# Will this change to a Trainium2 kernel pass its check?

The kernel runs 3 model parts in a row (wan, longf, mobilellm) on the 8 cores of one Trainium2 chip. It is written with Tile and Bass and kept as a source tree under src/, which a build step joins into one file. The check builds it, runs it in the instruction-level simulator with the race detector on, and compares the outputs with a reference. The source before the change passes.

## The change

~~~diff
--- a/src/common/rows.py
+++ b/src/common/rows.py
@@ -2,7 +2,9 @@
 OWN = 80
 def turn_rows(kit, s, dsts, src, banks, ready):
     pe = s.pe
-    for j, dst in enumerate(dsts):
+    for j in range(len(ready)):
+        dst, at = (dsts[j], 0) if len(dsts) > 1 else (dsts[0], 3 * j)
+        out = dst[:, at:at + 3, :]
         p = kit.bank16(banks[j])[:, 0:3 * OWN]
         pe.after(s.dve, ready[j])
         for f in range(3):
@@ -10,7 +12,7 @@
         line = s.act if j % 2 else s.dve
         line.after(pe, pe.did(last))
         view = p.rearrange("p (a b) -> p a b", a=3)
-        line.did(line.engine.activation(dst[:], view, ACT.Copy) if line is s.act else line.engine.tensor_copy(dst[:], view))
+        line.did(line.engine.activation(out, view, ACT.Copy) if line is s.act else line.engine.tensor_copy(out, view))
         s.finish(line, dst, kit.ps[banks[j] // 2])
 def wide_block(src, at, rows=128):
     return src[0:rows, at:at + 128]
--- a/src/longf/rows.py
+++ b/src/longf/rows.py
@@ -110,7 +110,7 @@
         rsqrt(s, st[:, 19:20], st[:, 18:19], "eps6", 1.0 / 1152)
         dve.after(act)
         ready = [dve.did(nc.vector.tensor_scalar(out=sb["m_y"][:, cut], in0=sb["y1"][:, cut], scalar1=st[:, 19:20], scalar2=None, op0=ALU.mult)) for cut in (slice(0, 384), slice(384, 768))]
-        turn_rows(kit, s, [sb["m_ys0"], sb["m_ys1"]], sb["m_y"], (2, 3), ready)
+        turn_rows(kit, s, [sb["m_ys"]], sb["m_y"], (2, 3), ready)
         s.finish(dve, sb["y1"], sb["l_z"], sb["l_x1"], sb["l_gm"], sb["l_bm"], sb["l_stat"], sb["m_y"], kit.ps[0])
         s.finish(act, sb["l_sq"], sb["eps5"], sb["eps6"], sb["y1"])
         s.finish(pe, sb["l_hid"], sb["ident"], sb["ones_sq"], sb["l_brow"], sb["m_y"], sb["heat"], kit.ps[2])
--- a/src/mobilellm/attention.py
+++ b/src/mobilellm/attention.py
@@ -22,10 +22,11 @@
     nc, sb = kit.nc, kit.sb
     with section(kit, "mobilellm projections") as s:
         pe, dve, act = s.pe, s.dve, s.act
-        warm(kit, s, 7, 28)
+        warm(kit, s, 7, 24)
+        copied = []
         for f in range(6):
-            dve.did(nc.vector.tensor_copy(sb["m_xt"][:, f, :, :], token_major(sb[f"m_yt{f // 3}"][:])[:, f % 3, :, :]))
-        pe.after(dve)
+            line, dst, src = (dve, act)[f % 2], sb["m_xt"][:, f, :, :], token_major(sb["m_yt"][:])[:, f, :, :]
+            copied.append((line, line.did(nc.scalar.activation(dst, src, ACT.Copy) if line is act else nc.vector.tensor_copy(dst, src))))
         x = sb["m_xt"][:].rearrange("p f r u -> p f (r u)")
         free, ends = {}, []
         turns = (("m_qa", 0, 128), ("m_k", 256, 128), ("m_qb", 128, 64))
@@ -41,6 +42,8 @@
                 pe.after(dve, free[i - 2])
             at = C.FIRST + 128 * i
             for k in range(C.KT):
+                if i == 0 and k < 6:
+                    pe.after(*copied[k])
                 last = nc.tensor.matmul(p, lhsT=x[:, k % 6, at:at + 128], rhs=sb["m_wqkv"][:, k, :], start=k == 0, stop=k == C.KT - 1)
             act.after(pe, pe.did(last))
             n = act.did(nc.scalar.activation(sb["m_v"][:, i, :], p[:, 256:320], ACT.Copy))
@@ -59,8 +62,8 @@
             else:
                 dve.did(nc.vector.tensor_scalar(out=sb[name][:], in0=src, scalar1=C.SCALE, scalar2=None, op0=ALU.mult))
             s.finish(line, sb[name], kit.ps[(4 + j) // 2])
-        s.finish(dve, sb["m_ra"], sb["m_rb"], sb["m_rot"], sb["m_cos2"], sb["m_sin2"], sb["m_yt0"], sb["m_yt1"], sb["m_xt"], kit.ps[0])
-        s.finish(act, sb["m_v"], kit.ps[0])
+        s.finish(dve, sb["m_ra"], sb["m_rb"], sb["m_rot"], sb["m_cos2"], sb["m_sin2"], sb["m_yt"], sb["m_xt"], kit.ps[0])
+        s.finish(act, sb["m_v"], kit.ps[0], sb["m_yt"], sb["m_xt"])
         s.finish(pe, sb["m_xt"], sb["m_wqkv"], sb["m_rot"], sb["ident"], sb["heat"], kit.ps[3])
 def unit(kit, n):
     sb, (i, h) = kit.sb, divmod(n, 3)
--- a/src/mobilellm/config.py
+++ b/src/mobilellm/config.py
@@ -9,15 +9,15 @@
     ("m_wqkv", [128, KT, 320], BF, "l_up", "m_qkv"), ("m_wffn", [128, KT, 768], BF, "l_out", "m_up"),
     ("m_cos", [128, 4, 32], BF, "l_o", "l_up"), ("m_sin", [128, 4, 32], BF, "l_o", "l_up"),
     ("m_cos2", [128, 4, 64], BF, "l_up", "m_qkv"), ("m_sin2", [128, 4, 64], BF, "l_up", "m_qkv"),
-    ("m_y", [OWN, 768], BF, "l_down", "l_down"), *((f"m_ys{j}", [128, 3, OWN], BF, "l_down", "m_in") for j in range(2)), *((f"m_yt{j}", [128, 8, 3, OWN], BF, "l_down", "m_qkv") for j in range(2)),
+    ("m_y", [OWN, 768], BF, "l_down", "l_down"), ("m_ys", [128, 6, OWN], BF, "l_down", "m_in"), ("m_yt", [128, 8, 6, OWN], BF, "l_down", "m_qkv"),
     ("m_xt", [128, 6, 8, OWN], BF, "m_qkv", "m_qkv"),
     ("m_ra", [128, 2, 256], BF, "m_qkv", "m_qkv"), ("m_rb", [128, 2, 256], BF, "m_qkv", "m_qkv"), ("m_rot", [128, 4, 6, 64], BF, "m_qkv", "m_qkv"),
     ("m_qa", [128, T], BF, "m_qkv", "m_attn"), ("m_qb", [64, T], BF, "m_qkv", "m_attn"), ("m_k", [128, T], BF, "m_qkv", "m_attn"),
     ("m_v", [128, 4, 64], BF, "m_qkv", "m_attn"),
     ("m_mix", [128, 2, 640], BF, "l_up", "m_o"), ("m_mix_all", [128, 16 * OWN + 48], BF, "m_attn", "m_o"),
-    ("m_x1", [OWN, D], F32, "m_o", "m_out"), ("m_sq", [OWN, D], BF, "m_o", "m_o"), ("m_h", [OWN, D], BF, "m_o", "m_o"), *((f"m_hs{j}", [128, 3, OWN], BF, "m_o", "m_up") for j in range(3)),
-    *((f"m_ht{j}", [128, 8, 3, OWN], BF, "m_o", "m_up") for j in range(3)), ("m_sg", [128, 3, T], BF, "m_up", "m_up"), ("m_hid", [128, 3, T], BF, "m_up", "m_down"),
-    *((f"m_part{j}", [128, 3, 640], BF, "m_down", "m_out") for j in range(3)), *((f"m_part_all{j}", [128, 24 * OWN + 48], BF, "m_down", "m_out") for j in range(3)),
+    ("m_x1", [OWN, D], F32, "m_o", "m_out"), ("m_sq", [OWN, D], BF, "m_o", "m_o"), ("m_h", [OWN, D], BF, "m_o", "m_o"), ("m_hs", [128, KT, OWN], BF, "m_o", "m_up"),
+    ("m_ht", [128, 8, KT, OWN], BF, "m_o", "m_up"), ("m_sg", [128, 3, T], BF, "m_up", "m_up"), ("m_hid", [128, 3, T], BF, "m_up", "m_down"),
+    *((f"m_part{j}", [128, 8, 3, OWN], BF, "m_down", "m_out") for j in range(3)), *((f"m_part_all{j}", [128, 24 * OWN + 48], BF, "m_down", "m_out") for j in range(3)),
     *((f"y2_{c}", [OWN, 384], BF, "m_out", "m_out") for c in range(3)), *((f"y2_all{c}", [OWN, 8, 384], BF, "m_out", "m_out") for c in range(3)),
 ]
 def loads(kit):
--- a/src/mobilellm/enter.py
+++ b/src/mobilellm/enter.py
@@ -16,7 +16,7 @@
         s.finish(s.dve, sb["m_cos"], sb["m_sin"], sb["m_cos2"], sb["m_sin2"], sb["m_mix"])
 def spread(kit):
     flat = lambda x, dims: x[:].rearrange(f"{dims} f u -> {dims} (f u)")
-    gather(kit, [(flat(kit.sb[f"m_yt{j}"], "p r"), flat(kit.sb[f"m_ys{j}"], "p")) for j in range(2)], "R p f -> S p R f")
+    gather(kit, [(flat(kit.sb["m_yt"], "p r"), flat(kit.sb["m_ys"], "p"))], "R p f -> S p R f")
 def fold_attention(kit):
     sb = kit.sb
     with section(kit, "mobilellm gain a") as s:
--- a/src/mobilellm/rows.py
+++ b/src/mobilellm/rows.py
@@ -36,18 +36,18 @@
         rsqrt(s, st[:, 4:5], st[:, 3:4], "eps6", 1.0 / C.D)
         dve.after(act)
         ready = [dve.did(nc.vector.tensor_scalar(out=sb["m_h"][:, cut(c)], in0=sb["m_x1"][:, cut(c)], scalar1=st[:, 4:5], scalar2=None, op0=ALU.mult)) for c in range(3)]
-        turn_rows(kit, s, [sb[f"m_hs{j}"] for j in range(3)], sb["m_h"], (3, 4, 5), ready)
+        turn_rows(kit, s, [sb["m_hs"]], sb["m_h"], (3, 4, 5), ready)
         s.finish(dve, sb["m_x1"], sb["y1"], sb["l_stat"], sb["m_h"], kit.ps[0], kit.ps[1])
         s.finish(act, sb["m_sq"], sb["m_x1"], sb["eps6"])
         s.finish(pe, sb["m_mix_all"], sb["m_h"], sb["ident"], sb["heat"], kit.ps[3])
     flat = lambda x, dims: x[:].rearrange(f"{dims} f u -> {dims} (f u)")
-    gather(kit, [(flat(sb[f"m_ht{j}"], "p r"), flat(sb[f"m_hs{j}"], "p")) for j in range(3)], "R p f -> S p R f")
+    gather(kit, [(flat(sb["m_ht"], "p r"), flat(sb["m_hs"], "p"))], "R p f -> S p R f")
 def up(kit):
     nc, sb = kit.nc, kit.sb
     with section(kit, "mobilellm up") as s:
         pe, dve, act = s.pe, s.dve, s.act
         freed = {}
-        warm(kit, s, 4, 24)
+        warm(kit, s, 4, 20)
         for m in range(3):
             banks = [kit.bank(2 * (m % 2) + a) for a in range(2)]
             if m >= 2:
@@ -55,8 +55,8 @@
             for a in range(2):
                 for lo, hi in ((0, 32), (32, 512)):
                     for k in range(C.KT):
-                        w, x = sb["m_wffn"][:, k, 384 * a + 128 * m:384 * a + 128 * m + 128], sb[f"m_ht{k // 3}"]
-                        rhs = x[:, 1, k % 3, 48:80] if hi == 32 else x[:, 2:8, k % 3, :]
+                        w, x = sb["m_wffn"][:, k, 384 * a + 128 * m:384 * a + 128 * m + 128], sb["m_ht"]
+                        rhs = x[:, 1, k, 48:80] if hi == 32 else x[:, 2:8, k, :]
                         last = nc.tensor.matmul(banks[a][:, lo:hi], lhsT=w, rhs=rhs, start=k == 0, stop=k == C.KT - 1)
                 n = pe.did(last)
                 if a == 0:
@@ -66,12 +66,12 @@
             dve.after(act)
             freed[m] = dve.did(nc.vector.tensor_tensor(out=sb["m_hid"][:, m, :], in0=banks[1], in1=sb["m_sg"][:, m, :], op=ALU.mult))
         s.finish(dve, sb["m_hid"], sb["m_sg"], kit.ps[0], kit.ps[1])
-        s.finish(pe, sb["heat"], kit.ps[2], sb["ident"], sb["m_wffn"], *(sb[f"m_ht{j}"] for j in range(3)))
+        s.finish(pe, sb["heat"], kit.ps[2], sb["ident"], sb["m_wffn"], sb["m_ht"])
 def down(kit):
     nc, sb = kit.nc, kit.sb
     with section(kit, "mobilellm down") as s:
         pe, dve, act = s.pe, s.dve, s.act
-        zeroed = {j: s.pool.did(nc.gpsimd.memset(sb[f"m_part{j}"][:, :, 0:C.FIRST], 0.0)) for j in range(3)}
+        zeroed = {j: s.pool.did(nc.gpsimd.memset(sb[f"m_part{j}"][:, 0:2, :, :], 0.0)) for j in range(3)}
         for j in range(3):
             pad(s, s.pool, sb[f"m_part_all{j}"])
         w = [s.weights(f"m_down{i}") for i in range(2)]
@@ -82,9 +82,11 @@
                 pe.after(*freed[m - 4])
             for k in range(3):
                 last = nc.tensor.matmul(p, lhsT=w[k // 2][:, k % 2, 128 * m:128 * m + 128], rhs=sb["m_hid"][:, k, :], start=k == 0, stop=k == 2)
-            line, out = (act, dve)[m % 2], sb[f"m_part{m // 3}"][:, m % 3, C.FIRST:]
+            line, out = (act, dve)[m % 2], sb[f"m_part{m // 3}"][:, :, m % 3, :]
             line.after(pe, pe.did(last))
-            freed[m] = (line, line.did(nc.scalar.activation(out, p, ACT.Copy) if line is act else nc.vector.tensor_copy(out, p)))
+            line.after(s.pool, zeroed[m // 3])
+            for dst, src in ((out[:, 1, 48:80], p[:, 0:32]), (out[:, 2:8, :], p[:, 32:512].rearrange("p (r u) -> p r u", u=OWN))):
+                freed[m] = (line, line.did(nc.scalar.activation(dst, src, ACT.Copy) if line is act else nc.vector.tensor_copy(dst, src)))
             s.finish(line, sb[f"m_part{m // 3}"], n=freed[m][1])
         for j in range(3):
             s.finish(s.pool, sb[f"m_part{j}"], n=zeroed[j])
@@ -93,8 +95,8 @@
         s.finish(act, kit.ps[2], kit.ps[3])
         s.finish(dve, kit.ps[2], kit.ps[3])
         s.finish(pe, sb["m_hid"])
-    dst = [sb[f"m_part_all{j}"][:, 0:24 * OWN].rearrange("p (r m u) -> p r m u", r=8, u=OWN) for j in range(3)]
-    scatter(kit, [(dst[j], sb[f"m_part{j}"][:]) for j in range(3)], "R p m (S u) -> S p R m u")
+    dst = [sb[f"m_part_all{j}"][:, 0:24 * OWN].rearrange("p (r f) -> p r f", r=8) for j in range(3)]
+    scatter(kit, [(dst[j], sb[f"m_part{j}"][:].rearrange("p s m u -> p s (m u)")) for j in range(3)], "R p S f -> S p R f")
 def total(kit):
     nc, sb = kit.nc, kit.sb
     with section(kit, "mobilellm total") as s:
--- a/src/schedule.py
+++ b/src/schedule.py
@@ -37,19 +37,19 @@
     nc = kit.nc
     consts.build(kit)
     begin(kit)
-    mod.first(kit)
+    norm.measure(kit)
     small_loads(kit)
-    nc.scalar.preload_act_table_set(EXP_SET)
     norm.run(kit)
     norm.rope_tables(kit)
     qkv.queries(kit)
     qkv.keys(kit)
     qkv.values(kit)
+    mod.second(kit)
     qkv.turned_keys(kit)
     qkv.turned_queries(kit)
     late_loads(kit)
+    mod.spread(kit)
     w_attention.run(kit)
-    mod.spread(kit)
     output.run(kit)
     query.run(kit)
     cross.run(kit)
--- a/src/wan/config.py
+++ b/src/wan/config.py
@@ -18,8 +18,8 @@
     ("cond_row", [1, 384], BF, "w_mod", "w_mod"), ("cond", [128, 3], BF, "w_mod", "w_attn"),
     ("vec_rows", [90, 128], BF, "w_mod", "w_mod"), ("vecs", [128, 90], F32, "w_mod", "w_up"),
     ("mod_a", [128, 12], F32, "w_mod", "w_mod"), ("mod_a_row", [12, 128], F32, "w_mod", "w_ln"), ("mod_a_rows", [12, 8, 128], F32, "w_mod", "w_ln"),
-    ("mod_b", [128, 24], F32, "w_qkv", "w_qkv"), ("mod_b_row", [24, 128], F32, "w_qkv", "w_attn"), ("mod_b_rows", [24, 8, 128], F32, "w_qkv", "w_mix"),
-    ("gate_rows", [12, 2, 128], BF, "w_mix", "w_o"),
+    ("mod_b", [128, 24], F32, "w_qkv", "w_qkv"), ("mod_b_row", [24, 128], F32, "w_qkv", "w_attn"), ("mod_b_rows", [24, 8, 128], F32, "w_qkv", "w_attn"),
+    ("gate_rows", [12, 2, 128], BF, "w_qkv", "w_attn"),
     ("mod", [128, 72], F32, "w_mod", "w_co"),
     ("mem", [128, D], BF, "w_mod", "w_qkv"), ("mem_t", [128, KT, 128], BF, "w_qkv", "w_qkv"),
     ("mk", [128, G], BF, "w_qkv", "w_qkv"), ("memkv", [128, 6, 128], BF, "w_qkv", "w_attn"),
@@ -41,7 +41,7 @@
     ("prob", [128, 3, 1024], BF, "w_attn", "m_attn"), ("prob_t", [128, 3, 1024], BF, "w_attn", "m_attn"),
     ("diag", [128, 3, 128], BF, "w_attn", "m_attn"), ("att_stat", [128, 16], F32, "w_attn", "m_attn"),
     *((f"mix{h}", [128, 8, 64], BF, "w_attn", "w_mix") for h in range(3)), *((f"mix_all{h}", [128, 8, 64], BF, "w_attn", "w_o") for h in range(3)),
-    ("x_own", [128, D], BF, "w_qkv", "w_o"), ("gate2", [128, D], BF, "w_mix", "w_o"), ("gate5", [128, D], BF, "w_mix", "w_down"),
+    ("x_own", [128, D], BF, "w_qkv", "w_o"), ("gate2", [128, D], BF, "w_attn", "w_o"), ("gate5", [128, D], BF, "w_attn", "w_down"),
     ("x1", [128, D], F32, "w_o", "w_co"), ("x1_b", [128, D], BF, "w_o", "w_o"), *((f"x1_t{c}", [128, 4, 128], BF, "w_o", "w_cq") for c in range(3)),
     ("q2", [128, D], BF, "w_cq", "w_cq"), *((f"q2_t{c}", [128, 4, 128], BF, "w_cq", "w_cross") for c in range(3)), ("cq", [128, 4], F32, "w_cq", "w_cross"),
     ("p2", [128, H, 256], BF, "w_cross", "w_cross"), ("p2_t", [128, 2 * H, 128], BF, "w_cross", "w_cross"),
--- a/src/wan/mod.py
+++ b/src/wan/mod.py
@@ -34,27 +34,29 @@
             out = psum[:, n * t:n * t + n]
             last = kit.nc.tensor.matmul(out, lhsT=rows[:, 2 * g + t, :], rhs=kit.sb["ident_f"][0:n, 0:n], start=g == 0, stop=g == 3)
     return s.pe.did(last)
-def first(kit):
-    nc, sb = kit.nc, kit.sb
-    with section(kit, "wan modulation a") as s:
-        pe, dve, act = s.pe, s.dve, s.act
-        cond, vecs = kit.bank(7)[:, 0:3], kit.bank16(6)[:, 0:90]
-        for k in range(3):
-            last = nc.tensor.matmul(cond[:, k:k + 1], lhsT=sb["cond_row"][0:1, k * 128:k * 128 + 128], rhs=sb["ones_sq"][0:1, 0:1], start=True, stop=True)
-        act.after(pe, pe.did(last))
-        act.did(nc.scalar.activation(sb["cond"][:], cond, ACT.Silu))
-        pe.did(nc.tensor.transpose(vecs, sb["vec_rows"][:, :], sb["ident"][0:90, 0:90]))
-        dve.after(pe)
-        dve.did(nc.vector.tensor_copy(sb["vecs"][:], vecs))
-        s.finish(dve, sb["vecs"])
-        pe.after(act)
-        cols, rows = kit.bank(5)[:, 0:12], kit.bank(4)[0:12, 0:128]
-        partial(kit, s, ["w_mod_a0", "w_mod_a1"], 2, 12, cols)
-        rows_out(kit, s, sb["mod_a"][:], cols, sb["mod_a_row"][:], rows)
-        s.finish(dve, sb["mod_a"], sb["mod_a_row"], kit.ps[3], kit.ps[2])
-        s.finish(pe, sb["cond_row"], sb["vec_rows"], sb["cond"], sb["ident"], sb["ident_f"], sb["ones_sq"])
-        s.finish(act, kit.ps[3])
-    gather(kit, [(sb["mod_a_rows"][:], sb["mod_a_row"][:])], "R p f -> S p R f")
+def vectors(kit, s):
+    nc, sb, (pe, dve, act) = kit.nc, kit.sb, (s.pe, s.dve, s.act)
+    cond, vecs = kit.bank(7)[:, 0:3], kit.bank16(6)[:, 0:90]
+    for k in range(3):
+        last = nc.tensor.matmul(cond[:, k:k + 1], lhsT=sb["cond_row"][0:1, k * 128:k * 128 + 128], rhs=sb["ones_sq"][0:1, 0:1], start=True, stop=True)
+    act.after(pe, pe.did(last))
+    act.did(nc.scalar.activation(sb["cond"][:], cond, ACT.Silu))
+    s.finish(act, kit.ps[3])
+    pe.did(nc.tensor.transpose(vecs, sb["vec_rows"][:, :], sb["ident"][0:90, 0:90]))
+    dve.after(pe)
+    dve.did(nc.vector.tensor_copy(sb["vecs"][:], vecs))
+    s.finish(dve, sb["vecs"], kit.ps[3])
+    pe.after(act)
+    s.finish(pe, sb["cond_row"], sb["vec_rows"], sb["ident"], sb["ones_sq"])
+def first(kit, s):
+    sb = kit.sb
+    cols, rows = kit.bank(5)[:, 0:12], kit.bank(4)[0:12, 0:128]
+    partial(kit, s, ["w_mod_a0", "w_mod_a1"], 2, 12, cols)
+    rows_out(kit, s, sb["mod_a"][:], cols, sb["mod_a_row"][:], rows)
+    s.finish(s.dve, sb["mod_a"], sb["mod_a_row"], kit.ps[2])
+    s.finish(s.pe, sb["cond"], sb["ident_f"])
+def spread_first(kit):
+    gather(kit, [(kit.sb["mod_a_rows"][:], kit.sb["mod_a_row"][:])], "R p f -> S p R f")
 def apply_first(kit, s, psum):
     nc, sb = kit.nc, kit.sb
     add_up(kit, s, sb["mod_a_rows"], psum)
--- a/src/wan/norm.py
+++ b/src/wan/norm.py
@@ -1,9 +1,8 @@
-from src.common.base import ACT, ALU
+from src.common.base import ACT, ALU, EXP_SET
 from src.common.lines import section
 from src.common.norms import moments, normalize, rsqrt, stats
 from src.common.warm import warm
-from src.wan import config as C
-from src.wan.mod import apply_first
+from src.wan import config as C, mod
 from src.wan.tokens import half
 def load(kit, s, piece, engine, pid):
     x = kit.sb[f"x_half{piece}"]
@@ -11,76 +10,80 @@
 def load_rope(kit, s, engine, pid):
     for name in ("cos", "sin"):
         s.load("load_d", kit.sb[name], half(kit.sb[name], kit.ins[f"wan_{name}"], pid % 2, 0, 4), engine)
-def run(kit):
+def tile(kit, i):
+    return kit.sb[f"x_half{i // 2}"][:, i % 2, :]
+def measure(kit):
     nc, sb = kit.nc, kit.sb
-    with section(kit, "wan first norm") as s:
-        pe, dve, act = s.pe, s.dve, s.act
+    with section(kit, "wan modulation a, norm") as s:
+        act, dve = s.act, s.dve
         st = [sb["ln_stat"][:, 21 * i:21 * i + 21] for i in range(C.TILES)]
-        normal, turned, emptied = {}, {}, {}
-        tile = lambda i: sb[f"x_half{i // 2}"][:, i % 2, :]
-        def measure(i):
+        ends = {}
+        def look(i):
             for c in range(3):
-                stats(s, tile(i), st[i], c, 3)
+                stats(s, tile(kit, i), st[i], c, 3)
             moments(s, st[i], 3)
             act.after(dve)
             rsqrt(s, st[i][:, 20:21], st[i][:, 19:20], "eps6")
-        def divide(i, n):
-            dve.after(act, n)
-            normal[i] = normalize(s, tile(i), tile(i), st[i][:, 18:19], st[i][:, 20:21])
+            ends[i] = act.n
+        def divide(i):
+            dve.after(act, ends[i])
+            normalize(s, tile(kit, i), tile(kit, i), st[i][:, 18:19], st[i][:, 20:21])
+        mod.vectors(kit, s)
+        nc.scalar.preload_act_table_set(EXP_SET)
+        warm(kit, s, 2, 8)
+        look(0)
+        look(1)
+        divide(0)
+        divide(1)
+        s.finish(dve, sb["x_half0"])
+        mod.first(kit, s)
+        look(2)
+        look(3)
+        divide(2)
+        divide(3)
+        s.finish(dve, sb["x_half1"])
+        s.finish(act, sb["ln_stat"], sb["eps6"])
+        s.finish(s.pe, sb["heat"], kit.ps[1])
+    mod.spread_first(kit)
+def run(kit):
+    nc, sb = kit.nc, kit.sb
+    with section(kit, "wan norm turned") as s:
+        pe, dve, act = s.pe, s.dve, s.act
+        turned, emptied = {}, {}
         def turn(b, k):
             j = 12 * b + k
             p = kit.bank16(j % 4)[:, 0:256]
             if j >= 4:
                 pe.after(*emptied[j - 4])
             for a in range(2):
-                i = 2 * b + a
-                last = nc.tensor.transpose(p[:, a * 128:(a + 1) * 128], tile(i)[:, k * 128:(k + 1) * 128], sb["ident"][:])
+                last = nc.tensor.transpose(p[:, a * 128:(a + 1) * 128], tile(kit, 2 * b + a)[:, k * 128:(k + 1) * 128], sb["ident"][:])
             turned[j] = pe.did(last)
         def modulate(b, k):
             j = 12 * b + k
             p, out = kit.bank16(j % 4)[:, 0:256], sb[f"h_t{b}"][:, k, :]
             scale, shift = sb["mod"][:, 12 + k:13 + k], sb["mod"][:, k:k + 1]
-            line = (act, dve)[k % 2]
+            line = act if k % 3 == 0 else dve
             line.after(pe, turned[j])
             if line is dve:
                 n = dve.did(nc.vector.tensor_scalar(out=out, in0=p, scalar1=scale, scalar2=shift, op0=ALU.mult, op1=ALU.add))
             else:
                 n = act.did(nc.scalar.activation(out, p, ACT.Identity, scale=scale, bias=shift))
             emptied[j] = (line, n)
-            if k >= C.KT - 2:
+            if k >= C.KT - 3:
                 s.finish(line, sb[f"h_t{b}"])
-        measure(0)
-        a0 = act.n
-        measure(1)
-        divide(0, a0)
-        divide(1, act.n)
         warm(kit, s, 4, 8)
-        ready = apply_first(kit, s, kit.bank(7)[:, 0:24])
+        ready = mod.apply_first(kit, s, kit.bank(7)[:, 0:24])
         act.after(dve, ready)
-        pe.after(dve, normal[1])
-        for k in range(4):
+        dve.after(dve, ready)
+        for k in range(3):
             turn(0, k)
-        measure(2)
-        a2 = act.n
-        for k in range(C.KT):
-            modulate(0, k)
-            if k + 4 < C.KT:
-                turn(0, k + 4)
-            if k == 5:
-                measure(3)
-                a3 = act.n
-        divide(2, a2)
-        divide(3, a3)
-        pe.after(dve, normal[3])
-        for k in range(C.KT):
-            turn(1, k)
-            if k >= 3:
-                modulate(1, k - 3)
-        for k in range(C.KT - 3, C.KT):
-            modulate(1, k)
+        for j in range(24):
+            modulate(j // 12, j % 12)
+            if j + 3 < 24:
+                turn((j + 3) // 12, (j + 3) % 12)
         s.finish(pe, sb["x_half0"], sb["x_half1"], sb["ident"], sb["ident_f"], sb["mod_a_rows"], sb["heat"], kit.ps[2])
         s.finish(dve, sb["mod"], sb["vecs"], kit.ps[0], kit.ps[1], kit.ps[3])
-        s.finish(act, sb["ln_stat"], sb["eps6"], kit.ps[1], kit.ps[0])
+        s.finish(act, kit.ps[1], kit.ps[0])
 def rope_tables(kit):
     nc, sb = kit.nc, kit.sb
     with section(kit, "wan rotary tables") as s:
--- a/src/wan/qkv.py
+++ b/src/wan/qkv.py
@@ -2,7 +2,7 @@
 from src.common.exchange import gather, swap
 from src.common.lines import section
 from src.common.norms import rsqrt
-from src.wan import config as C, memkv, mod
+from src.wan import config as C, memkv
 from src.wan.bias import bias_row
 QUERIES, KEYS = 0, 1
 def project(kit, s, name, i, psum):
@@ -118,6 +118,5 @@
         s.finish(s.act, sb["memkv"], kit.ps[3])
         s.finish(s.dve, sb["diag8"], sb["diag_m"], sb["rstd"])
         s.finish(s.pe, sb["rot"], sb["mk"], sb["ident"])
-    mod.second(kit)
     memkv.share(kit)
 
~~~

## Review

The change merges tiles m_ys, m_yt, m_hs and m_ht, moves the first modulation into the norm section, moves the call of mod.second from src/wan/qkv.py to src/schedule.py, and moves mod.spread within src/schedule.py. Which files make up src/, so that the code behind sections, waits and tile lifetimes can be located?

~~~text
$ wc -l src/*
     1 src/NAME
   206 src/build.py
    53 src/common/arena.py
   119 src/common/attend.py
    27 src/common/base.py
    27 src/common/consts.py
    45 src/common/exchange.py
    73 src/common/lines.py
    15 src/common/norms.py
    21 src/common/rows.py
    54 src/common/stream.py
     3 src/common/warm.py
    59 src/longf/attention.py
    37 src/longf/config.py
    46 src/longf/enter.py
   118 src/longf/rows.py
     7 src/main.py
    88 src/mobilellm/attention.py
    46 src/mobilellm/config.py
    37 src/mobilellm/enter.py
   119 src/mobilellm/rows.py
   116 src/schedule.py
    26 src/wan/attention.py
    19 src/wan/bias.py
    77 src/wan/config.py
   102 src/wan/cross.py
    47 src/wan/cross_output.py
    89 src/wan/ffn.py
    48 src/wan/memkv.py
    94 src/wan/mod.py
    90 src/wan/norm.py
    27 src/wan/output.py
   122 src/wan/qkv.py
    31 src/wan/query.py
    25 src/wan/tokens.py
    37 src/wan/wide.py
  2151 total
~~~

The listing gave 36 entries; src/common/lines.py with 73 lines likely holds section, after, did and finish. Which semaphore operations do after, did and finish perform, and what does finish release for a tile?

~~~text
$ cat -n src/common/lines.py | sed -n '1,73p'
1	from contextlib import contextmanager
2	class Line:
3	    def __init__(self, engine, sem):
4	        self.engine, self.sem, self.n = engine, sem, 0
5	    def did(self, inst, by=1):
6	        inst.then_inc(self.sem, by)
7	        self.n += by
8	        return self.n
9	    def after(self, line, n=None):
10	        self.engine.wait_ge(line.sem, line.n if n is None else n)
11	class Section:
12	    def __init__(self, kit):
13	        nc, sem = kit.nc, kit.sems
14	        self.kit, self.done, self.loaded, self.read, self.groups = kit, {}, {}, {}, {}
15	        self.pe, self.dve, self.act = Line(nc.tensor, sem["pe"]), Line(nc.vector, sem["dve"]), Line(nc.scalar, sem["act"])
16	        self.pool, self.sp = Line(nc.gpsimd, sem["pool"]), Line(nc.sync, sem["sp"])
17	    def finish(self, line, *tensors, n=None):
18	        self.done.setdefault((line.sem, line.n if n is None else n), []).extend(t[:] for t in tensors)
19	    def load(self, group, tensor, parts, engine=None):
20	        engine = engine or self.kit.nc.sync
21	        sem = self.kit.sems[group]
22	        entry = self.groups.setdefault(group, [sem, 0, []])
23	        for dst, src in parts:
24	            engine.dma_start(out=dst, in_=src).then_inc(sem, 16)
25	            entry[1] += 16
26	        entry[2].append(tensor)
27	    def weights(self, name, line=None):
28	        stream = self.kit.stream
29	        slot = stream.slot(name)
30	        if slot in self.loaded:
31	            (line or self.pe).engine.wait_ge(stream.sems[slot], self.loaded[slot])
32	        return stream.get(name)
33	    def drop(self, name, line=None, n=None, hold=False):
34	        stream, line = self.kit.stream, line or self.pe
35	        self.read[stream.slot(name)] = (line, line.n if n is None else n)
36	        stream.release(name)
37	        if not hold:
38	            self.refill()
39	    def refill(self, line=None, n=None):
40	        stream = self.kit.stream
41	        if line:
42	            self.sp.after(line, n)
43	        while (slot := stream.free()) is not None:
44	            if slot in self.read:
45	                self.sp.after(*self.read[slot])
46	            self.loaded[slot] = stream.issue(self.loaded.get(slot, 0))
47	    def prefetch(self, count):
48	        stream = self.kit.stream
49	        for _ in range(count):
50	            slot = stream.free()
51	            self.loaded[slot] = stream.issue()
52	    def keep(self, *names):
53	        stream = self.kit.stream
54	        for name in names:
55	            self.read[stream.slot(name)] = (self.pe, self.pe.n)
56	    def close(self):
57	        stream = self.kit.stream
58	        for slot, (line, n) in self.read.items():
59	            if slot not in self.loaded:
60	                self.finish(line, stream.slots[slot], n=n)
61	        for line in (self.pe, self.dve, self.act, self.pool, self.sp):
62	            if line.n:
63	                self.done.setdefault((line.sem, line.n), [])
64	        for sem, n, tensors in self.groups.values():
65	            self.done.setdefault((sem, n), []).extend(t[:] for t in tensors)
66	        for slot, n in self.loaded.items():
67	            self.done.setdefault((stream.sems[slot], n), []).append(stream.slots[slot][:])
68	@contextmanager
69	def section(kit, name):
70	    s = Section(kit)
71	    with kit.tc.tile_critical(name=name, done=s.done):
72	        yield s
73	        s.close()
~~~

The listing gave src/common/arena.py 53 lines, which likely places the tiles in memory by their phase spans. How are tile addresses chosen, and what makes two tiles share bytes?

~~~text
$ cat -n src/common/arena.py | sed -n '1,53p'
1	from src.common.base import BF, F32, U8, nbytes
2	ARENA_BYTES = 206 * 1024
3	RING_SLOTS, SLOT_BYTES = 18, 6144
4	PAD = 64
5	FAR = 5
6	def round_up(n):
7	    return (n + PAD - 1) // PAD * PAD
8	def plan(rows, stages, base):
9	    for far in range(FAR, 0, -1):
10	        out = place(rows, stages, base, far)
11	        if not isinstance(out, str):
12	            return out
13	    raise AssertionError(out)
14	def place(rows, stages, base, far):
15	    at = {s: i for i, s in enumerate(stages)}
16	    size_of = lambda r: round_up(nbytes(r[1], r[2]))
17	    life = lambda r: at[r[4]] - at[r[3]] + 1
18	    todo = sorted(rows, key=lambda r: (life(r) < len(stages), -life(r) * size_of(r), r[0]))
19	    placed, out = [], {}
20	    for name, shape, dtype, first, last in todo:
21	        lo, hi, size = at[first], at[last], round_up(nbytes(shape, dtype))
22	        assert lo <= hi and name not in out, name
23	        best = None
24	        for offset in sorted({0, *(o + s for o, s, _, _ in placed), *(o - size for o, _, _, _ in placed)}):
25	            if offset < 0 or offset + size > base:
26	                continue
27	            gap = far
28	            for o, s, a, b in placed:
29	                if o < offset + size and offset < o + s:
30	                    gap = min(gap, a - hi if a > hi else lo - b)
31	            if gap > 0 and (best is None or gap > best[0]):
32	                best = (gap, offset)
33	        if not best:
34	            return f"{name}: no {size} bytes at {first}..{last}"
35	        placed.append((best[1], size, lo, hi))
36	        out[name] = (best[1], shape, dtype)
37	    return out
38	class Arena:
39	    def __init__(self, ctx, nc, rows, stages):
40	        region = ctx.enter_context(nc.sbuf_tensor("arena", [128, ARENA_BYTES], U8))
41	        base = nc.lookup_mloc(region).addr
42	        self.ring = [
43	            nc.alloc_sbuf_tensor_at(f"ring{i}", [128, SLOT_BYTES // 2], BF, offset=base + i * SLOT_BYTES)
44	            for i in range(RING_SLOTS)
45	        ]
46	        above = base + RING_SLOTS * SLOT_BYTES
47	        self.of = {
48	            name: nc.alloc_sbuf_tensor_at(name, list(shape), dtype, offset=above + offset)
49	            for name, (offset, shape, dtype) in plan(rows, stages, ARENA_BYTES - RING_SLOTS * SLOT_BYTES).items()
50	        }
51	        self.ps = [ctx.enter_context(nc.psum_tensor(f"ps{i}", [128, 1024], F32)) for i in range(4)]
52	    def __getitem__(self, name):
53	        return self.of[name]
~~~

lines.py showed did as then_inc, after as wait_ge at the current or given count, finish as tensors recorded by semaphore and count for a tile_critical. What do partial, rows_out and second in src/wan/mod.py read and write?

~~~text
$ cat -n src/wan/mod.py | sed -n '1,80p'
1	from src.common.base import ACT, ALU, BF
2	from src.common.exchange import gather
3	from src.common.lines import section
4	from src.wan import config as C
5	def load(kit, s):
6	    sb, ins, act = kit.sb, kit.ins, kit.nc.scalar
7	    s.load("load_a", sb["cond_row"], [(sb["cond_row"][:], ins["wan_cond"][:, :])], act)
8	    rows, blocks = sb["vec_rows"], lambda x: x.rearrange("(a b) -> a b", b=128)
9	    s.load("load_a", rows, [
10	        (rows[0:72, :], blocks(ins["wan_b_mod"][:])), (rows[72:89, :], blocks(ins["wan_b_up"][0:2176])),
11	        (rows[89:90, :], blocks(ins["wan_b_up"][2112:2240])),
12	    ], act)
13	def partial(kit, s, names, per, blocks, psum):
14	    views = [s.weights(n) for n in names]
15	    for b in range(blocks):
16	        for k in range(3):
17	            w = views[k // per][:, k % per, b * 128:b * 128 + 128]
18	            last = kit.nc.tensor.matmul(psum[:, b:b + 1], lhsT=w, rhs=kit.sb["cond"][:, k:k + 1], start=k == 0, stop=k == 2)
19	    s.pe.did(last)
20	    for n in names:
21	        s.drop(n)
22	def rows_out(kit, s, cols, psum, rows, psum_out):
23	    nc = kit.nc
24	    s.dve.after(s.pe)
25	    s.dve.did(nc.vector.tensor_copy(cols, psum))
26	    s.pe.after(s.dve)
27	    s.pe.did(nc.tensor.transpose(psum_out, cols, kit.sb["ident_f"][:]))
28	    s.dve.after(s.pe)
29	    s.dve.did(nc.vector.tensor_copy(rows, psum_out))
30	def add_up(kit, s, rows, psum):
31	    n = rows.shape[0]
32	    for t in range(2):
33	        for g in range(4):
34	            out = psum[:, n * t:n * t + n]
35	            last = kit.nc.tensor.matmul(out, lhsT=rows[:, 2 * g + t, :], rhs=kit.sb["ident_f"][0:n, 0:n], start=g == 0, stop=g == 3)
36	    return s.pe.did(last)
37	def first(kit):
38	    nc, sb = kit.nc, kit.sb
39	    with section(kit, "wan modulation a") as s:
40	        pe, dve, act = s.pe, s.dve, s.act
41	        cond, vecs = kit.bank(7)[:, 0:3], kit.bank16(6)[:, 0:90]
42	        for k in range(3):
43	            last = nc.tensor.matmul(cond[:, k:k + 1], lhsT=sb["cond_row"][0:1, k * 128:k * 128 + 128], rhs=sb["ones_sq"][0:1, 0:1], start=True, stop=True)
44	        act.after(pe, pe.did(last))
45	        act.did(nc.scalar.activation(sb["cond"][:], cond, ACT.Silu))
46	        pe.did(nc.tensor.transpose(vecs, sb["vec_rows"][:, :], sb["ident"][0:90, 0:90]))
47	        dve.after(pe)
48	        dve.did(nc.vector.tensor_copy(sb["vecs"][:], vecs))
49	        s.finish(dve, sb["vecs"])
50	        pe.after(act)
51	        cols, rows = kit.bank(5)[:, 0:12], kit.bank(4)[0:12, 0:128]
52	        partial(kit, s, ["w_mod_a0", "w_mod_a1"], 2, 12, cols)
53	        rows_out(kit, s, sb["mod_a"][:], cols, sb["mod_a_row"][:], rows)
54	        s.finish(dve, sb["mod_a"], sb["mod_a_row"], kit.ps[3], kit.ps[2])
55	        s.finish(pe, sb["cond_row"], sb["vec_rows"], sb["cond"], sb["ident"], sb["ident_f"], sb["ones_sq"])
56	        s.finish(act, kit.ps[3])
57	    gather(kit, [(sb["mod_a_rows"][:], sb["mod_a_row"][:])], "R p f -> S p R f")
58	def apply_first(kit, s, psum):
59	    nc, sb = kit.nc, kit.sb
60	    add_up(kit, s, sb["mod_a_rows"], psum)
61	    s.dve.after(s.pe)
62	    s.dve.did(nc.vector.tensor_tensor(out=sb["mod"][:, 0:24], in0=psum, in1=sb["vecs"][:, 0:24], op=ALU.add))
63	    s.dve.after(s.dve)
64	    return s.dve.did(nc.vector.tensor_scalar(out=sb["mod"][:, 12:24], in0=sb["mod"][:, 12:24], scalar1=1.0, scalar2=None, op0=ALU.add))
65	def second(kit):
66	    nc, sb = kit.nc, kit.sb
67	    with section(kit, "wan modulation b") as s:
68	        cols, rows = kit.bank(7)[:, 0:24], kit.bank(6)[0:24, 0:128]
69	        partial(kit, s, ["w_mod_b0", "w_mod_b1", "w_mod_b2"], 1, 24, cols)
70	        rows_out(kit, s, sb["mod_b"][:], cols, sb["mod_b_row"][:], rows)
71	        s.finish(s.dve, sb["mod_b"], sb["mod_b_row"], kit.ps[3])
72	        s.finish(s.pe, sb["cond"], sb["ident_f"])
73	    gather(kit, [(sb["mod_b_rows"][:], sb["mod_b_row"][:])], "R p f -> S p R f")
74	def spread(kit):
75	    nc, sb = kit.nc, kit.sb
76	    with section(kit, "wan modulation spread") as s:
77	        pe, dve = s.pe, s.dve
78	        psum = kit.bank(7)[:, 0:48]
79	        add_up(kit, s, sb["mod_b_rows"], psum)
80	        dve.after(pe)
~~~

arena.py places tiles by stage spans, so two tiles may share bytes when their spans do not overlap. Which stages and spans does src/wan/config.py give to gate_rows, mod_b_rows, gate2, gate5 and the tiles beside them?

~~~text
$ cat -n src/wan/config.py | sed -n '1,77p'
1	from src.common.base import BF, F32, ds
2	from src.common.stream import Load, block
3	T, D, H, MEM = 1024, 1536, 12, 256
4	KT, HEADS, G, TILES = 12, 3, 384, 4
5	SCALE = 0.088388348
6	HID = 2240
7	HT = 18
8	UP_BLOCKS = [(c, min(512, HID - c)) for c in range(0, HID, 512)]
9	HALF = D // 2
10	GROUPED = ("core_a", "core_b")
11	SPEC = {
12	    "wan_w_mod": (GROUPED, None), "wan_cond": (None, GROUPED), "wan_mem": ("hbm", None), "wan_w_up": (None, "hbm"), "wan_b_up": ("hbm",), "wan_w_down": ("hbm", None),
13	    **{f"wan_w_{n}": (None, GROUPED) for n in ("q", "k", "v", "ck", "cv")},
14	    **{f"wan_{n}": (GROUPED,) for n in ("b_q", "b_k", "b_v", "b_ck", "b_cv", "g_qn", "g_kn", "g_ckn")},
15	}
16	STAGES = ["w_mod", "w_ln", "w_qkv", "w_attn", "w_mix", "w_o", "w_cq", "w_cross", "w_co", "w_up", "w_down", "w_out"]
17	BUFFERS = [
18	    ("cond_row", [1, 384], BF, "w_mod", "w_mod"), ("cond", [128, 3], BF, "w_mod", "w_attn"),
19	    ("vec_rows", [90, 128], BF, "w_mod", "w_mod"), ("vecs", [128, 90], F32, "w_mod", "w_up"),
20	    ("mod_a", [128, 12], F32, "w_mod", "w_mod"), ("mod_a_row", [12, 128], F32, "w_mod", "w_ln"), ("mod_a_rows", [12, 8, 128], F32, "w_mod", "w_ln"),
21	    ("mod_b", [128, 24], F32, "w_qkv", "w_qkv"), ("mod_b_row", [24, 128], F32, "w_qkv", "w_attn"), ("mod_b_rows", [24, 8, 128], F32, "w_qkv", "w_mix"),
22	    ("gate_rows", [12, 2, 128], BF, "w_mix", "w_o"),
23	    ("mod", [128, 72], F32, "w_mod", "w_co"),
24	    ("mem", [128, D], BF, "w_mod", "w_qkv"), ("mem_t", [128, KT, 128], BF, "w_qkv", "w_qkv"),
25	    ("mk", [128, G], BF, "w_qkv", "w_qkv"), ("memkv", [128, 6, 128], BF, "w_qkv", "w_attn"),
26	    ("memkv_all", [128, 8, 6, 128], BF, "w_qkv", "w_cross"),
27	    ("brow", [128, D], BF, "w_qkv", "w_down"), ("brow_g", [128, 768], BF, "w_mod", "w_qkv"),
28	    ("g_q", [128, G], BF, "w_mod", "w_qkv"), ("g_k", [128, G], BF, "w_mod", "w_qkv"), ("g_ck", [128, G], BF, "w_mod", "w_qkv"),
29	    ("g_cq", [128, D], BF, "w_qkv", "w_cq"),
30	    *((f"x_half{j}", [128, 2, D], BF, "w_mod", "w_ln") for j in range(2)), ("ln_stat", [128, 84], F32, "w_ln", "w_ln"), *((f"h_t{b}", [128, KT, 256], BF, "w_ln", "w_qkv") for b in range(2)),
31	    ("cos", [128, TILES, 64], BF, "w_mod", "w_ln"), ("sin", [128, TILES, 64], BF, "w_mod", "w_ln"),
32	    ("cos2", [128, TILES, 64, 2], BF, "w_ln", "w_qkv"), ("sin2", [128, TILES, 64, 2], BF, "w_ln", "w_qkv"),
33	    ("raw", [128, 2, G], BF, "w_qkv", "w_qkv"), ("rope_a", [128, 2, G], BF, "w_qkv", "w_qkv"), ("rope_b", [128, 2, G], BF, "w_qkv", "w_qkv"),
34	    ("rot", [128, 2, TILES, G], BF, "w_qkv", "w_qkv"), ("square", [128, 512], BF, "w_qkv", "w_cq"),
35	    ("ssq", [128, 9], F32, "w_qkv", "w_qkv"), ("sum_row", [9, 128], F32, "w_qkv", "w_qkv"), ("sum_rows", [72, 128], F32, "w_qkv", "w_qkv"),
36	    ("rstd", [128, 9], F32, "w_qkv", "w_qkv"), ("stat", [128, 64], F32, "w_cross", "w_co"),
37	    ("diag8", [128, 8, 128], BF, "w_qkv", "w_qkv"), ("diag4", [128, 4, 128], BF, "w_cross", "w_cross"), ("diag_m", [128, 128], BF, "w_qkv", "w_qkv"),
38	    ("k_own", [128, HEADS, 512], BF, "w_qkv", "w_attn"), ("k_oth", [128, HEADS, 512], BF, "w_qkv", "w_attn"),
39	    ("v_own", [128, TILES, G], BF, "w_qkv", "w_attn"), ("v_oth", [128, TILES, G], BF, "w_qkv", "w_attn"),
40	    ("q_t", [128, HEADS, 512], BF, "w_qkv", "w_attn"),
41	    ("prob", [128, 3, 1024], BF, "w_attn", "m_attn"), ("prob_t", [128, 3, 1024], BF, "w_attn", "m_attn"),
42	    ("diag", [128, 3, 128], BF, "w_attn", "m_attn"), ("att_stat", [128, 16], F32, "w_attn", "m_attn"),
43	    *((f"mix{h}", [128, 8, 64], BF, "w_attn", "w_mix") for h in range(3)), *((f"mix_all{h}", [128, 8, 64], BF, "w_attn", "w_o") for h in range(3)),
44	    ("x_own", [128, D], BF, "w_qkv", "w_o"), ("gate2", [128, D], BF, "w_mix", "w_o"), ("gate5", [128, D], BF, "w_mix", "w_down"),
45	    ("x1", [128, D], F32, "w_o", "w_co"), ("x1_b", [128, D], BF, "w_o", "w_o"), *((f"x1_t{c}", [128, 4, 128], BF, "w_o", "w_cq") for c in range(3)),
46	    ("q2", [128, D], BF, "w_cq", "w_cq"), *((f"q2_t{c}", [128, 4, 128], BF, "w_cq", "w_cross") for c in range(3)), ("cq", [128, 4], F32, "w_cq", "w_cross"),
47	    ("p2", [128, H, 256], BF, "w_cross", "w_cross"), ("p2_t", [128, 2 * H, 128], BF, "w_cross", "w_cross"),
48	    *((f"cmix{c}", [128, 4, 128], BF, "w_cross", "w_co") for c in range(3)), ("x2", [128, D], F32, "w_co", "w_down"),
49	    ("x2_h", [128, D], BF, "w_co", "w_co"), *((f"h2{o}{c}", [128, 4, 128], BF, "w_co", "w_up") for c in range(3) for o in ("", "_oth")),
50	    ("hid", [128, HT, 256], BF, "w_up", "w_down"), ("x2g", [128, HALF], F32, "w_down", "w_down"),
51	    *((f"part{i}{o}", [128, HALF], BF, "w_down", "w_down") for i in range(2) for o in ("", "_oth")),
52	    *((f"y0_{h}", [128, HALF], BF, "w_down", "l_o") for h in ("lo", "hi")),
53	]
54	def loads(kit):
55	    ins, out = kit.ins, []
56	    rows = lambda src, k, n: src[k * 128:(k + n) * 128].rearrange("(k p) c -> p k c", p=128)
57	    def grouped(name):
58	        w = ins[f"wan_w_{name}"]
59	        return [block(f"w_{name}{i}", rows(w, 6 * i, 6), (6, G)) for i in range(2)]
60	    w_a, w_b = (ins["wan_w_mod"][:, ds(kit.pid_sp % 2 * n + at, n)] for at, n in ((0, D), (3072, 2 * D)))
61	    first = [block(f"w_mod_a{k // 2}", rows(w_a, k, n), (n, D)) for k, n in ((0, 2), (2, 1))]
62	    rest = [block(f"w_mod_b{k}", rows(w_b, k, 1), (1, 2 * D)) for k in range(3)]
63	    out += first + grouped("q") + grouped("k") + grouped("ck") + grouped("v") + grouped("cv") + rest
64	    w_o = ins["wan_w_o"][:, :].rearrange("(g h p) c -> p g h c", h=3, p=128)
65	    out += [block(f"w_o{i}", w_o[:, i % 2 * 2:i % 2 * 2 + 2, i // 2, :], (2, D)) for i in range(6)]
66	    for name in ("cq", "co"):
67	        out += [block(f"w_{name}{i}", rows(ins[f"wan_w_{name}"], 2 * i, 2), (2, D)) for i in range(6)]
68	    for b, (c, n) in enumerate(UP_BLOCKS):
69	        out += [block(f"w_up{b}_{i}", rows(ins["wan_w_up"], 6 * i, 6)[:, :, c:c + n], (6, n)) for i in range(2)]
70	    w = ins["wan_w_down"]
71	    for half in range(2):
72	        cols = slice(half * HALF, (half + 1) * HALF)
73	        out += [block(f"w_down{half}_{i}", rows(w, 4 * i, 4)[:, :, cols], (4, HALF)) for i in range(4)]
74	        last = lambda view, cols=cols: [(view[:, 0, :], w[2048:2176, cols]), (view[64:128, 1, :], w[2176:2240, cols])]
75	        out.append(Load(f"w_down{half}_4", (2, HALF), last))
76	    assert all(isinstance(x, Load) for x in out)
77	    return out
~~~

wan/config.py gives ln_stat the span w_ln and mod_a, cond_row and vec_rows the span w_mod, yet the changed measure uses ln_stat beside them. It orders the streamed weights as mod_a, q, k, ck, v, cv, then mod_b, while the diff moves mod.second earlier. How does src/common/stream.py bind names to slots, and does it demand a release order?

~~~text
$ cat -n src/common/stream.py | sed -n '1,54p'
1	from src.common.arena import RING_SLOTS, SLOT_BYTES
2	class Load:
3	    def __init__(self, name, shape, parts):
4	        size = 2
5	        for d in shape:
6	            size *= d
7	        assert size <= SLOT_BYTES, (name, size)
8	        self.name, self.shape, self.parts = name, shape, parts
9	PIECE = 512
10	WHOLE = 1537
11	def pieces(dst, src):
12	    n = dst.shape[-1]
13	    parts = -(-n // PIECE)
14	    if parts == 1 or n % parts or n >= WHOLE:
15	        return [(dst, src)]
16	    size = n // parts
17	    at = (slice(None),) * (len(dst.shape) - 1)
18	    return [(dst[(*at, slice(i * size, (i + 1) * size))], src[(*at, slice(i * size, (i + 1) * size))]) for i in range(parts)]
19	def block(name, src, shape):
20	    return Load(name, shape, lambda view: [(view, src)])
21	class Stream:
22	    def __init__(self, kit, loads):
23	        self.nc, self.slots, self.loads = kit.nc, kit.sb.ring, loads
24	        self.at = {load.name: i for i, load in enumerate(loads)}
25	        assert len(self.at) == len(loads)
26	        self.issued, self.released = 0, 0
27	        self.sems = [kit.tc.alloc_semaphore(f"slot{i}") for i in range(RING_SLOTS)]
28	    def view(self, i):
29	        load = self.loads[i]
30	        n = 1
31	        for d in load.shape:
32	            n *= d
33	        flat = self.slots[i % RING_SLOTS][:, 0:n]
34	        dims = " ".join(f"d{j}" for j in range(len(load.shape)))
35	        return flat.rearrange(f"p ({dims}) -> p {dims}", **{f"d{j}": d for j, d in enumerate(load.shape)})
36	    def issue(self, count=0):
37	        i = self.issued
38	        for dst, src in (piece for pair in self.loads[i].parts(self.view(i)) for piece in pieces(*pair)):
39	            self.nc.sync.dma_start(out=dst, in_=src).then_inc(self.sems[i % RING_SLOTS], 16)
40	            count += 16
41	        self.issued += 1
42	        return count
43	    def slot(self, name):
44	        return self.at[name] % RING_SLOTS
45	    def free(self):
46	        ready = self.issued < min(len(self.loads), self.released + RING_SLOTS)
47	        return self.issued % RING_SLOTS if ready else None
48	    def release(self, name):
49	        assert self.at[name] == self.released, (name, self.loads[self.released].name)
50	        self.released += 1
51	    def get(self, name):
52	        i = self.at[name]
53	        assert self.released <= i < self.issued, (name, i, self.released, self.issued)
54	        return self.view(i)
~~~

The diff hunk for src/mobilellm/attention.py starts at line 22 and shows copies split between dve and act. What is the old full project, which matmul on m_xt comes first, and which tiles and banks are finished?

~~~text
$ cat -n src/mobilellm/attention.py | sed -n '1,70p'
1	from src.common.attend import Attend, Unit
2	from src.common.base import ACT, ALU
3	from src.common.exchange import scatter
4	from src.common.lines import section
5	from src.common.rows import OWN, pad, token_major
6	from src.common.warm import warm
7	from src.mobilellm import config as C
8	def rotate(kit, s, i, p, free):
9	    nc, sb, dve = kit.nc, kit.sb, s.dve
10	    heads = lambda x: x.rearrange("p (h e) -> p h e", h=4)
11	    x, a, b = heads(p[:, 0:256]), heads(sb["m_ra"][:, i % 2, :]), heads(sb["m_rb"][:, i % 2, :])
12	    dve.did(nc.vector.tensor_tensor(out=a, in0=x, in1=sb["m_cos2"][:, i, :].unsqueeze(1).to_broadcast([128, 4, 64]), op=ALU.mult))
13	    for half in range(2):
14	        to, frm = slice(32 * half, 32 * half + 32), slice(32 - 32 * half, 64 - 32 * half)
15	        sin = sb["m_sin2"][:, i, to].unsqueeze(1).to_broadcast([128, 4, 32])
16	        free[i] = dve.did(nc.vector.tensor_tensor(out=b[:, :, to], in0=x[:, :, frm], in1=sin, op=ALU.mult))
17	    dve.after(dve)
18	    rot, twice = sb["m_rot"][:, i, :, :], lambda v: v[:, 3:4, :].to_broadcast([128, 2, 64])
19	    dve.did(nc.vector.tensor_tensor(out=rot[:, 0:3, :], in0=a[:, 0:3, :], in1=b[:, 0:3, :], op=ALU.add))
20	    return dve.did(nc.vector.tensor_tensor(out=rot[:, 4:6, :], in0=twice(a), in1=twice(b), op=ALU.add))
21	def project(kit):
22	    nc, sb = kit.nc, kit.sb
23	    with section(kit, "mobilellm projections") as s:
24	        pe, dve, act = s.pe, s.dve, s.act
25	        warm(kit, s, 7, 28)
26	        for f in range(6):
27	            dve.did(nc.vector.tensor_copy(sb["m_xt"][:, f, :, :], token_major(sb[f"m_yt{f // 3}"][:])[:, f % 3, :, :]))
28	        pe.after(dve)
29	        x = sb["m_xt"][:].rearrange("p f r u -> p f (r u)")
30	        free, ends = {}, []
31	        turns = (("m_qa", 0, 128), ("m_k", 256, 128), ("m_qb", 128, 64))
32	        def turn(i):
33	            pe.after(dve, ends[i])
34	            flat = sb["m_rot"][:, i, :, :].rearrange("p h e -> p (h e)")
35	            for j, (name, lo, n) in enumerate(turns):
36	                last = nc.tensor.transpose(kit.bank16(4 + j)[0:n, 128 * i:128 * i + 128], flat[:, lo:lo + n], sb["ident"][:])
37	            return last
38	        for i in range(4):
39	            p = kit.bank(i % 2)[:, 0:320]
40	            if i >= 2:
41	                pe.after(dve, free[i - 2])
42	            at = C.FIRST + 128 * i
43	            for k in range(C.KT):
44	                last = nc.tensor.matmul(p, lhsT=x[:, k % 6, at:at + 128], rhs=sb["m_wqkv"][:, k, :], start=k == 0, stop=k == C.KT - 1)
45	            act.after(pe, pe.did(last))
46	            n = act.did(nc.scalar.activation(sb["m_v"][:, i, :], p[:, 256:320], ACT.Copy))
47	            dve.after(act, n)
48	            ends.append(rotate(kit, s, i, p, free))
49	            if i >= 2:
50	                turn(i - 2)
51	        turn(2)
52	        n = pe.did(turn(3))
53	        for j, (name, lo, width) in enumerate(turns):
54	            line = act if j == 1 else dve
55	            line.after(pe, n)
56	            src = kit.bank16(4 + j)[0:width, 0:512]
57	            if j == 1:
58	                act.did(nc.scalar.activation(sb[name][:], src, ACT.Copy))
59	            else:
60	                dve.did(nc.vector.tensor_scalar(out=sb[name][:], in0=src, scalar1=C.SCALE, scalar2=None, op0=ALU.mult))
61	            s.finish(line, sb[name], kit.ps[(4 + j) // 2])
62	        s.finish(dve, sb["m_ra"], sb["m_rb"], sb["m_rot"], sb["m_cos2"], sb["m_sin2"], sb["m_yt0"], sb["m_yt1"], sb["m_xt"], kit.ps[0])
63	        s.finish(act, sb["m_v"], kit.ps[0])
64	        s.finish(pe, sb["m_xt"], sb["m_wqkv"], sb["m_rot"], sb["ident"], sb["heat"], kit.ps[3])
65	def unit(kit, n):
66	    sb, (i, h) = kit.sb, divmod(n, 3)
67	    part = slice(64, 128) if h == 1 else slice(0, 64)
68	    tile, at = slice(128 * i, 128 * i + 128), slice(C.FIRST + 128 * i, C.FIRST + 128 * i + 128)
69	    o = kit.bank(7 if h == 2 else 5 + i % 2)
70	    def store(dve):
~~~

The merge in the diff changes turn_rows and drops m_ys0, m_ys1, m_hs0 and the like. Which callers of turn_rows are in src, and does any reader name an old tile?

~~~text
$ grep -rnE 'turn_rows|token_major|def warm|def pad|m_y[st]|m_h[st]|m_part|heat|gate_rows|mod_b_rows|gate[25]|w_attention|load_late|def gather|ln_stat' src
src/wan/norm.py:18:        st = [sb["ln_stat"][:, 21 * i:21 * i + 21] for i in range(C.TILES)]
src/wan/norm.py:81:        s.finish(pe, sb["x_half0"], sb["x_half1"], sb["ident"], sb["ident_f"], sb["mod_a_rows"], sb["heat"], kit.ps[2])
src/wan/norm.py:83:        s.finish(act, sb["ln_stat"], sb["eps6"], kit.ps[1], kit.ps[0])
src/wan/bias.py:8:def load_late(kit, s, engine):
src/wan/cross.py:101:        s.finish(s.pe, sb["memkv_all"], sb["p2"], sb["p2_t"], sb["heat"], *(sb[f"q2_t{c}"] for c in range(3)))
src/wan/config.py:21:    ("mod_b", [128, 24], F32, "w_qkv", "w_qkv"), ("mod_b_row", [24, 128], F32, "w_qkv", "w_attn"), ("mod_b_rows", [24, 8, 128], F32, "w_qkv", "w_mix"),
src/wan/config.py:22:    ("gate_rows", [12, 2, 128], BF, "w_mix", "w_o"),
src/wan/config.py:30:    *((f"x_half{j}", [128, 2, D], BF, "w_mod", "w_ln") for j in range(2)), ("ln_stat", [128, 84], F32, "w_ln", "w_ln"), *((f"h_t{b}", [128, KT, 256], BF, "w_ln", "w_qkv") for b in range(2)),
src/wan/config.py:44:    ("x_own", [128, D], BF, "w_qkv", "w_o"), ("gate2", [128, D], BF, "w_mix", "w_o"), ("gate5", [128, D], BF, "w_mix", "w_down"),
src/wan/output.py:15:            dve.did(nc.vector.tensor_tensor(out=sb["x1"][:, cut(c)], in0=kit.bank(c), in1=sb["gate2"][:, cut(c)], op=ALU.mult))
src/wan/output.py:26:        s.finish(dve, sb["x1"], sb["x_own"], sb["gate2"])
src/wan/cross_output.py:46:        s.finish(pe, *(sb[f"cmix{c}"] for c in range(3)), sb["brow"], sb["ones_sq"], sb["x2_h"], sb["ident"], sb["heat"])
src/wan/mod.py:73:    gather(kit, [(sb["mod_b_rows"][:], sb["mod_b_row"][:])], "R p f -> S p R f")
src/wan/mod.py:79:        add_up(kit, s, sb["mod_b_rows"], psum)
src/wan/mod.py:87:            dve.did(nc.vector.tensor_copy(sb["gate_rows"][:, a, :], p))
src/wan/mod.py:89:        s.finish(dve, sb["mod"], sb["gate_rows"], sb["vecs"], kit.ps[2], kit.ps[3])
src/wan/mod.py:90:        s.finish(pe, sb["ident_f"], sb["mod_b_rows"])
src/wan/mod.py:92:    nc.scalar.dma_start(out=line[:, :].rearrange("a (b f) -> b a f", f=128), in_=sb["gate_rows"][:])
src/wan/mod.py:93:    for a, name in enumerate(("gate2", "gate5")):
src/wan/ffn.py:85:            dve.did(nc.vector.tensor_tensor(out=sb["x2g"][:, c * 384:(c + 1) * 384], in0=banks[c], in1=sb["gate5"][:, cut], op=ALU.mult))
src/wan/ffn.py:88:        s.finish(dve, sb["x2g"], y0, sb["x2"], sb["gate5"], kit.ps[2 * half + 1])
src/mobilellm/config.py:12:    ("m_y", [OWN, 768], BF, "l_down", "l_down"), *((f"m_ys{j}", [128, 3, OWN], BF, "l_down", "m_in") for j in range(2)), *((f"m_yt{j}", [128, 8, 3, OWN], BF, "l_down", "m_qkv") for j in range(2)),
src/mobilellm/config.py:18:    ("m_x1", [OWN, D], F32, "m_o", "m_out"), ("m_sq", [OWN, D], BF, "m_o", "m_o"), ("m_h", [OWN, D], BF, "m_o", "m_o"), *((f"m_hs{j}", [128, 3, OWN], BF, "m_o", "m_up") for j in range(3)),
src/mobilellm/config.py:19:    *((f"m_ht{j}", [128, 8, 3, OWN], BF, "m_o", "m_up") for j in range(3)), ("m_sg", [128, 3, T], BF, "m_up", "m_up"), ("m_hid", [128, 3, T], BF, "m_up", "m_down"),
src/mobilellm/config.py:20:    *((f"m_part{j}", [128, 3, 640], BF, "m_down", "m_out") for j in range(3)), *((f"m_part_all{j}", [128, 24 * OWN + 48], BF, "m_down", "m_out") for j in range(3)),
src/mobilellm/rows.py:5:from src.common.rows import OWN, pad, turn_rows, wide_block
src/mobilellm/rows.py:39:        turn_rows(kit, s, [sb[f"m_hs{j}"] for j in range(3)], sb["m_h"], (3, 4, 5), ready)
src/mobilellm/rows.py:42:        s.finish(pe, sb["m_mix_all"], sb["m_h"], sb["ident"], sb["heat"], kit.ps[3])
src/mobilellm/rows.py:44:    gather(kit, [(flat(sb[f"m_ht{j}"], "p r"), flat(sb[f"m_hs{j}"], "p")) for j in range(3)], "R p f -> S p R f")
src/mobilellm/rows.py:58:                        w, x = sb["m_wffn"][:, k, 384 * a + 128 * m:384 * a + 128 * m + 128], sb[f"m_ht{k // 3}"]
src/mobilellm/rows.py:69:        s.finish(pe, sb["heat"], kit.ps[2], sb["ident"], sb["m_wffn"], *(sb[f"m_ht{j}"] for j in range(3)))
src/mobilellm/rows.py:74:        zeroed = {j: s.pool.did(nc.gpsimd.memset(sb[f"m_part{j}"][:, :, 0:C.FIRST], 0.0)) for j in range(3)}
src/mobilellm/rows.py:76:            pad(s, s.pool, sb[f"m_part_all{j}"])
src/mobilellm/rows.py:85:            line, out = (act, dve)[m % 2], sb[f"m_part{m // 3}"][:, m % 3, C.FIRST:]
src/mobilellm/rows.py:88:            s.finish(line, sb[f"m_part{m // 3}"], n=freed[m][1])
src/mobilellm/rows.py:90:            s.finish(s.pool, sb[f"m_part{j}"], n=zeroed[j])
src/mobilellm/rows.py:96:    dst = [sb[f"m_part_all{j}"][:, 0:24 * OWN].rearrange("p (r m u) -> p r m u", r=8, u=OWN) for j in range(3)]
src/mobilellm/rows.py:97:    scatter(kit, [(dst[j], sb[f"m_part{j}"][:]) for j in range(3)], "R p m (S u) -> S p R m u")
src/mobilellm/rows.py:107:                        p[:, 128 * j:128 * j + 128], lhsT=wide_block(sb[f"m_part_all{c}"], (3 * r + j) * OWN), rhs=sb["ident"][:],
src/mobilellm/rows.py:112:            s.finish(pe, sb[f"m_part_all{c}"])
(69 lines in all)
~~~

The pattern, which also takes in names such as heat and gate2, matched 69 lines, and those printed include readers of the old tiles. Which pages of docs explain done and tile_critical entry?

~~~text
$ grep -rnE 'done=|tile_critical' docs
(library or docs, not printed)
~~~

The docs grep pointed to docs/trainium-docs/programming-models/02-tile.md lines 118 to 160 for done. ln_stat in the changed measure is finished on act while dve still reads it. What must done values cover, and what happens if they miss an access?

~~~text
$ cat -n docs/trainium-docs/programming-models/02-tile.md | sed -n '133,164p'
(library or docs, not printed)
~~~

The old turn_rows in the diff iterates over dsts and finishes each. Which callers of turn_rows and gather outside those printed exist, and with how many ready counts?

~~~text
$ grep -rnE 'turn_rows\(|ready = |m_ys|m_yt|(gather|scatter)\(kit|def warm|matmul\(kit.bank\(bank|preload_act' src
src/wan/norm.py:58:        ready = apply_first(kit, s, kit.bank(7)[:, 0:24])
src/wan/query.py:13:            ready = dve.did(nc.vector.tensor_tensor(out=sb["q2"][:, cut(c)], in0=kit.bank(c), in1=sb["g_cq"][:, cut(c)], op=ALU.mult))
src/wan/cross.py:84:        ready = x.diagonals(0)
src/wan/cross.py:90:        ready = x.diagonals(1)
src/wan/cross.py:94:        ready = x.diagonals(2)
src/wan/output.py:18:            ready = dve.did(nc.vector.tensor_tensor(out=sb["x1_b"][:, cut(c)], in0=sb["x1"][:, cut(c)], in1=sb["x_own"][:, cut(c)], op=ALU.add))
src/wan/cross_output.py:26:        ready = [normalize(s, sb["x2_h"][:, cut(c)], sb["x2"][:, cut(c)], st[:, 18:19], st[:, 20:21]) for c in range(3)]
src/wan/mod.py:57:    gather(kit, [(sb["mod_a_rows"][:], sb["mod_a_row"][:])], "R p f -> S p R f")
src/wan/mod.py:73:    gather(kit, [(sb["mod_b_rows"][:], sb["mod_b_row"][:])], "R p f -> S p R f")
src/wan/attention.py:26:    scatter(kit, [(sb[f"mix_all{h}"][:], sb[f"mix{h}"][:]) for h in range(C.HEADS)], "R p S j -> S p R j")
src/wan/memkv.py:48:    gather(kit, [(flat(kit.sb["memkv_all"], "p r"), flat(kit.sb["memkv"], "p"))], "R p f -> S p R f")
src/wan/qkv.py:66:    gather(kit, [(sb["sum_rows"][:], sb["sum_row"][:])], "R p f -> S (R p) f")
src/wan/qkv.py:103:        ready = [diagonal(kit, s, sb["diag8"][:, 4 + i, :], sb["rstd"][:, 4 + i:5 + i]) for i in range(C.TILES)]
src/wan/qkv.py:113:        ready = [diagonal(kit, s, sb["diag8"][:, i, :], sb["rstd"][:, i:i + 1]) for i in range(C.TILES)]
src/mobilellm/config.py:12:    ("m_y", [OWN, 768], BF, "l_down", "l_down"), *((f"m_ys{j}", [128, 3, OWN], BF, "l_down", "m_in") for j in range(2)), *((f"m_yt{j}", [128, 8, 3, OWN], BF, "l_down", "m_qkv") for j in range(2)),
src/mobilellm/rows.py:14:        nc.scalar.preload_act_table_set(EXP_SET)
src/mobilellm/rows.py:38:        ready = [dve.did(nc.vector.tensor_scalar(out=sb["m_h"][:, cut(c)], in0=sb["m_x1"][:, cut(c)], scalar1=st[:, 4:5], scalar2=None, op0=ALU.mult)) for c in range(3)]
src/mobilellm/rows.py:39:        turn_rows(kit, s, [sb[f"m_hs{j}"] for j in range(3)], sb["m_h"], (3, 4, 5), ready)
src/mobilellm/rows.py:44:    gather(kit, [(flat(sb[f"m_ht{j}"], "p r"), flat(sb[f"m_hs{j}"], "p")) for j in range(3)], "R p f -> S p R f")
src/mobilellm/rows.py:97:    scatter(kit, [(dst[j], sb[f"m_part{j}"][:]) for j in range(3)], "R p m (S u) -> S p R m u")
src/mobilellm/enter.py:19:    gather(kit, [(flat(kit.sb[f"m_yt{j}"], "p r"), flat(kit.sb[f"m_ys{j}"], "p")) for j in range(2)], "R p f -> S p R f")
src/mobilellm/attention.py:27:            dve.did(nc.vector.tensor_copy(sb["m_xt"][:, f, :, :], token_major(sb[f"m_yt{f // 3}"][:])[:, f % 3, :, :]))
src/mobilellm/attention.py:62:        s.finish(dve, sb["m_ra"], sb["m_rb"], sb["m_rot"], sb["m_cos2"], sb["m_sin2"], sb["m_yt0"], sb["m_yt1"], sb["m_xt"], kit.ps[0])
src/mobilellm/attention.py:88:    scatter(kit, [(dst, sb["m_mix"][:])], "R p a (S u) -> S p a R u")
src/schedule.py:42:    nc.scalar.preload_act_table_set(EXP_SET)
src/schedule.py:68:    nc.scalar.preload_act_table_set(EXP_SET)
src/schedule.py:86:    nc.scalar.preload_act_table_set(EXP_SET)
src/common/warm.py:1:def warm(kit, s, bank, count):
src/common/warm.py:3:        kit.nc.tensor.matmul(kit.bank(bank), lhsT=kit.sb["ident"][:], rhs=kit.sb["heat"][:], start=True, stop=True)
src/common/stream.py:46:        ready = self.issued < min(len(self.loads), self.released + RING_SLOTS)
src/common/rows.py:3:def turn_rows(kit, s, dsts, src, banks, ready):
src/common/exchange.py:12:def gather(kit, pairs, pattern):
src/common/exchange.py:14:def scatter(kit, pairs, pattern):
src/longf/rows.py:37:        nc.scalar.preload_act_table_set(EXP_SET)
src/longf/rows.py:51:        ready = norm(kit, s, banks, ends, sb["l_res"], "l_ga", "l_ba", sb["l_x1"], sb["l_x1b"])
src/longf/rows.py:52:        turn_rows(kit, s, [sb["l_x1t0"], sb["l_x1t1"]], sb["l_x1b"], (2, 3), ready)
src/longf/rows.py:83:        nc.scalar.preload_act_table_set(EXP_SET)
src/longf/rows.py:101:        ready = norm(kit, s, banks, ends, sb["l_x1"], "l_gm", "l_bm", sb["y1"])
src/longf/rows.py:112:        ready = [dve.did(nc.vector.tensor_scalar(out=sb["m_y"][:, cut], in0=sb["y1"][:, cut], scalar1=st[:, 19:20], scalar2=None, op0=ALU.mult)) for cut in (slice(0, 384), slice(384, 768))]
src/longf/rows.py:113:        turn_rows(kit, s, [sb["m_ys0"], sb["m_ys1"]], sb["m_y"], (2, 3), ready)
(42 lines in all)
~~~

The last grep named longf/rows.py lines 52 and 113 as callers. How many ready counts does norm in that file return?

~~~text
$ cat -n src/longf/rows.py | sed -n '1,55p'
1	from src.common.base import ACT, ALU
2	from src.common.lines import section
3	from src.common.norms import moments, rsqrt, stats
4	from src.common.base import EXP_SET
5	from src.common.rows import OWN, pad, turn_rows, wide_block
6	from src.common.warm import warm
7	from src.longf import config as C
8	def bias(kit, psum, row, lo, n):
9	    ones, rows = kit.sb["ones_sq"], kit.sb["l_brow"]
10	    kit.nc.tensor.matmul(psum, lhsT=ones[row:row + 1, :], rhs=rows[row:row + 1, lo:lo + n], start=True, stop=False)
11	def norm(kit, s, banks, ends, res, gain, shift, out, out16=None):
12	    nc, sb, dve = kit.nc, kit.sb, s.dve
13	    z, st = sb["l_z"], sb["l_stat"]
14	    cut = [slice(384 * c, 384 * c + 384) for c in range(2)]
15	    for c in range(2):
16	        dve.after(s.pe, ends[c])
17	        dve.did(nc.vector.tensor_tensor(out=z[:, cut[c]], in0=banks[c][0:OWN, :], in1=res[:, cut[c]], op=ALU.add))
18	        dve.after(dve)
19	        stats(s, z[:], st[0:OWN, :], c, 2)
20	    moments(s, st[0:OWN, :], 2)
21	    s.act.after(dve)
22	    rsqrt(s, st[0:OWN, 14:15], st[0:OWN, 13:14], "eps5")
23	    dve.after(dve)
24	    for c in range(2):
25	        dve.did(nc.vector.scalar_tensor_tensor(out=z[:, cut[c]], in0=z[:, cut[c]], scalar=st[0:OWN, 12:13], in1=sb[gain][:, cut[c]], op0=ALU.subtract, op1=ALU.mult))
26	    dve.after(s.act)
27	    dve.after(dve)
28	    counts = []
29	    for c in range(2):
30	        first = out16 or out
31	        counts.append(dve.did(nc.vector.scalar_tensor_tensor(out=first[:, cut[c]], in0=z[:, cut[c]], scalar=st[0:OWN, 14:15], in1=sb[shift][:, cut[c]], op0=ALU.mult, op1=ALU.add)))
32	    return counts
33	def output(kit):
34	    nc, sb = kit.nc, kit.sb
35	    with section(kit, "longf output") as s:
36	        pe, dve = s.pe, s.dve
37	        nc.scalar.preload_act_table_set(EXP_SET)
38	        warm(kit, s, 4, 12)
39	        banks = [kit.bank(c)[:, 0:384] for c in range(2)]
40	        views = [s.weights(f"l_o{i}") for i in range(2)]
41	        ends = []
42	        for c in range(2):
43	            bias(kit, banks[c], 0, 384 * c, 384)
44	            for r in range(8):
45	                rows = 64 if r % 2 else 128
46	                last = nc.tensor.matmul(banks[c], lhsT=wide_block(sb["l_mix_all"], OWN * r, rows), rhs=views[r // 4][0:rows, r % 4, 384 * c:384 * c + 384], start=False, stop=r == 7)
47	            ends.append(pe.did(last))
48	        s.drop("l_o0")
49	        s.drop("l_o1")
50	        warm(kit, s, 4, 12)
51	        ready = norm(kit, s, banks, ends, sb["l_res"], "l_ga", "l_ba", sb["l_x1"], sb["l_x1b"])
52	        turn_rows(kit, s, [sb["l_x1t0"], sb["l_x1t1"]], sb["l_x1b"], (2, 3), ready)
53	        for c in range(2):
54	            cut = slice(384 * c, 384 * c + 384)
55	            dve.did(nc.vector.scalar_tensor_tensor(out=sb["l_x1"][:, cut], in0=sb["l_z"][:, cut], scalar=sb["l_stat"][0:OWN, 14:15], in1=sb["l_ba"][:, cut], op0=ALU.mult, op1=ALU.add))
~~~

The last lines showed that longf norm returns two counts. Two points stay open: the exact arena plan and the bytes that follow ln_stat. Does the check on the changed kernel pass?

## Verdict

1. The change merges m_ys, m_yt, m_hs and m_ht, relays m_part, splits the m_xt copies, fuses modulation a with the norm, and moves mod.second and mod.spread.
2. m_xt: one dve wait guarded PE; now copied[k] is awaited for six features at i == 0, before k % 6 repeats. Both lines list m_yt and m_xt. Closed.
3. m_part: memset and copies were disjoint; now they meet at [1, 48:80], and line.after(s.pool, zeroed) orders them. In m_part_all, row r, block m stays at 240r + 80m, as wide_block reads. Closed.
4. turn_rows: longf norm returns two counts (longf/rows.py 28-32) for the call at line 52, line 112 makes two for the call at line 113, and mobilellm/rows.py 38 makes three for the call at line 39, so the three callers fit.
5. Stream: w_mod_b follows cv (wan/config.py 63), so releasing it after values satisfies stream.py 49.
6. ln_stat (w_ln) now runs beside mod_a, cond_row and vec_rows (w_mod). If bytes coincide, dve waits for both PE reads first, and mod_a is read before look(2); dve writes mod_a after divide(1) with no wait on dve between. Closed except for that write, if the bytes coincide.
7. norm.run: turn j waits for emptied[j-4]; dve and act wait for ready; h_t is finished at k = 9 (act) and 10, 11 (dve). Closed.
8. Open: ln_stat is finished at act's count, before dve's last divide reads it. Later act and dve writers are likely ordered by x_half1; a remote write there is unlikely.
9. Open: the arena plan was not worked out in full; a fit is likely. The likely outcome is a pass.

Forecast: passes.

## The check

~~~text
tile_stack_wan_longf_mobilellm.py: 34 modules, 1991 lines
Relative error of output 0 in the simulator: 2.558e-03
Relative error of output 1 in the simulator: 4.765e-03
Relative error of output 2 in the simulator: 6.048e-03
1 passed
~~~

## What the pass rests on

The run printed one pass with errors from 2.558e-03 to 6.048e-03. The memset of m_part rows 0 and 1 now overlaps the copies into row 1. In the changed rows.py, which lines order GpSimd before act and dve in down, and does a second wait on the pool stand there?

~~~text
$ cat -n src/mobilellm/rows.py | sed -n '70,119p'
70	def down(kit):
71	    nc, sb = kit.nc, kit.sb
72	    with section(kit, "mobilellm down") as s:
73	        pe, dve, act = s.pe, s.dve, s.act
74	        zeroed = {j: s.pool.did(nc.gpsimd.memset(sb[f"m_part{j}"][:, 0:2, :, :], 0.0)) for j in range(3)}
75	        for j in range(3):
76	            pad(s, s.pool, sb[f"m_part_all{j}"])
77	        w = [s.weights(f"m_down{i}") for i in range(2)]
78	        freed = {}
79	        for m in range(C.KT):
80	            p = kit.bank(4 + m % 4)
81	            if m >= 4:
82	                pe.after(*freed[m - 4])
83	            for k in range(3):
84	                last = nc.tensor.matmul(p, lhsT=w[k // 2][:, k % 2, 128 * m:128 * m + 128], rhs=sb["m_hid"][:, k, :], start=k == 0, stop=k == 2)
85	            line, out = (act, dve)[m % 2], sb[f"m_part{m // 3}"][:, :, m % 3, :]
86	            line.after(pe, pe.did(last))
87	            line.after(s.pool, zeroed[m // 3])
88	            for dst, src in ((out[:, 1, 48:80], p[:, 0:32]), (out[:, 2:8, :], p[:, 32:512].rearrange("p (r u) -> p r u", u=OWN))):
89	                freed[m] = (line, line.did(nc.scalar.activation(dst, src, ACT.Copy) if line is act else nc.vector.tensor_copy(dst, src)))
90	            s.finish(line, sb[f"m_part{m // 3}"], n=freed[m][1])
91	        for j in range(3):
92	            s.finish(s.pool, sb[f"m_part{j}"], n=zeroed[j])
93	        s.drop("m_down0")
94	        s.drop("m_down1")
95	        s.finish(act, kit.ps[2], kit.ps[3])
96	        s.finish(dve, kit.ps[2], kit.ps[3])
97	        s.finish(pe, sb["m_hid"])
98	    dst = [sb[f"m_part_all{j}"][:, 0:24 * OWN].rearrange("p (r f) -> p r f", r=8) for j in range(3)]
99	    scatter(kit, [(dst[j], sb[f"m_part{j}"][:].rearrange("p s m u -> p s (m u)")) for j in range(3)], "R p S f -> S p R f")
100	def total(kit):
101	    nc, sb = kit.nc, kit.sb
102	    with section(kit, "mobilellm total") as s:
103	        pe, dve = s.pe, s.dve
104	        for c in range(3):
105	            p = kit.bank(c)[:, 0:384]
106	            for j in range(3):
107	                for r in range(8):
108	                    last = nc.tensor.matmul(
109	                        p[:, 128 * j:128 * j + 128], lhsT=wide_block(sb[f"m_part_all{c}"], (3 * r + j) * OWN), rhs=sb["ident"][:],
110	                        start=j == 0 and r == 0, stop=j == 2 and r == 7, skip_group_check=True,
111	                    )
112	            dve.after(pe, pe.did(last))
113	            dve.did(nc.vector.tensor_tensor(out=sb[f"y2_{c}"][:], in0=p[0:OWN, :], in1=sb["m_x1"][:, cut(c)], op=ALU.add))
114	            s.finish(pe, sb[f"m_part_all{c}"])
115	            s.finish(dve, sb[f"y2_{c}"])
116	        s.finish(dve, sb["m_x1"], kit.ps[0], kit.ps[1])
117	        s.finish(pe, sb["ident"])
118	def store(engine, kit, c):
119	    out, every = kit.outs[2][:, cut(c)], kit.sb[f"y2_all{c}"]
~~~

Lines 81 to 90 answer it: line 86 waits on PE and line 87 is the one wait on the pool in this loop, while line 89, with the first pair of line 88, writes row 1 columns 48 to 80, inside the memset of line 74. Is anything else ordering GpSimd before these copies?

Line 87 of src/mobilellm/rows.py makes act and dve wait until GpSimd has zeroed rows 0 and 1 of m_part. In the new layout the copy into row 1, columns 48 to 80, writes bytes that the memset of line 74 also writes. Line 86 waits on PE, which reads m_hid and the weights and takes nothing from GpSimd in this loop. Without line 87 the two writes have no order between them, so the race detector should report a data race on an m_part tile, whichever write comes last.

~~~diff
--- a/src/mobilellm/rows.py
+++ b/src/mobilellm/rows.py
@@ -84,7 +84,6 @@
                 last = nc.tensor.matmul(p, lhsT=w[k // 2][:, k % 2, 128 * m:128 * m + 128], rhs=sb["m_hid"][:, k, :], start=k == 0, stop=k == 2)
             line, out = (act, dve)[m % 2], sb[f"m_part{m // 3}"][:, :, m % 3, :]
             line.after(pe, pe.did(last))
-            line.after(s.pool, zeroed[m // 3])
             for dst, src in ((out[:, 1, 48:80], p[:, 0:32]), (out[:, 2:8, :], p[:, 32:512].rearrange("p (r u) -> p r u", u=OWN))):
                 freed[m] = (line, line.did(nc.scalar.activation(dst, src, ACT.Copy) if line is act else nc.vector.tensor_copy(dst, src)))
             s.finish(line, sb[f"m_part{m // 3}"], n=freed[m][1])
~~~

The build should pass and the run should end in a data race: RaceCondition between the GpSimd memset of line 74 and the act or dve copy of line 89 on an m_part tile, likely m_part0.

~~~text
tile_stack_wan_longf_mobilellm.py: 34 modules, 1990 lines
E   concourse.bass_interp.WorkerRaceCondition: Worker process crashed during simulation: 1 (exit code 1), 2 (exit code 1), 3 (exit code 1), 4 (exit code 1), 5 (exit code 1), 6 (exit code 1), 7 (exit code 1), 8 (exit code 1)
E   Worker 1 raised bass_rust.RaceCondition: Single-core race (core 0)
E   WRITE(timed_kernel/m_part0_163) without proper synchronization with prior op WRITE(timed_kernel/m_part0_163) which is Pool instruction #18, but this WRITE is only synchronized with Pool instructions through #9.
E   Prior Instruction I-6926 :  PL Memset out=[dt.bfloat16@timed_kernel/m_part0_163_set:[[1920, 128], [1, 480]]] mode=Const constant=0  update:S[pool]++1 layer=timed_kernel
E   Current Instruction I-6936 : ACT Activation wait:S[pe]>=343 out=[dt.bfloat16@timed_kernel/m_part0_163_set+288:[[1920, 128], [1, 32]]] in=[dt.float32@ps2_set:[[1024, 128], [1, 32]], 0, 1, 0] func=ActivationFunctionType.Copy  update:S[act]++1 layer=timed_kernel
E   Prior WRITE AP: PhysicalAccessPattern(ap=[[1920, 128], [1, 480]], offset=0, dtype=dt.bfloat16, dynamic_ap_info=None, memref='timed_kernel/m_part0_163', memsetref='timed_kernel/m_part0_163_set', shape_register=None, bass_ap=None)
E   Current WRITE AP: PhysicalAccessPattern(ap=[[1920, 128], [1, 32]], offset=288, dtype=dt.bfloat16, dynamic_ap_info=None, memref='timed_kernel/m_part0_163', memsetref='timed_kernel/m_part0_163_set', shape_register=None, bass_ap=None)
E   Shadow view of prior WRITE:2386
E   Shadow view of current WRITE:2444
E   Prior Instruction Traceback:
E     File "test_sim_stack_wan_longf_mobilellm.py", line 1161, in test_tile_stack_wan_longf_mobilellm
E       _rtest()
E     File "test_sim_stack_wan_longf_mobilellm.py", line 867, in test_tile_stack_wan_longf_mobilellm
E       _ret = tile_stack_wan_longf_mobilellm_kernel(tc, ins, outs)
E     File "src/main.py:7, in tile_stack_wan_longf_mobilellm_kernel
E       schedule__run(tc, ins, outs)
E     File "src/schedule.py:116, in schedule__run
E       schedule__mobilellm_layer(kit)
E     File "src/schedule.py:94, in schedule__mobilellm_layer
E       mobilellm_rows__down(kit)
E     File "src/mobilellm/rows.py:74, in mobilellm_rows__down
E       zeroed = {j: s.pool.did(nc.gpsimd.memset(sb[f"m_part{j}"][:, 0:2, :, :], 0.0)) for j in range(3)}
E   Current Instruction Traceback:
E     File "test_sim_stack_wan_longf_mobilellm.py", line 1161, in test_tile_stack_wan_longf_mobilellm
E       _rtest()
E     File "test_sim_stack_wan_longf_mobilellm.py", line 867, in test_tile_stack_wan_longf_mobilellm
E       _ret = tile_stack_wan_longf_mobilellm_kernel(tc, ins, outs)
E     File "src/main.py:7, in tile_stack_wan_longf_mobilellm_kernel
E       schedule__run(tc, ins, outs)
E     File "src/schedule.py:116, in schedule__run
E       schedule__mobilellm_layer(kit)
E     File "src/schedule.py:94, in schedule__mobilellm_layer
E       mobilellm_rows__down(kit)
E     File "src/mobilellm/rows.py:88, in mobilellm_rows__down
E       freed[m] = (line, line.did(nc.scalar.activation(dst, src, common_base__ACT.Copy) if line is act else nc.vector.tensor_copy(dst, src)))
E   caused by RuntimeError: in instruction I-6936: OpDebugInfo(OpDebugInfoData { op_name: None, tensorizer_id: None, filename: Some("tile_stack_wan_longf_mobilellm.py"), lineno: Some(1007), bass_funcname: Some("mobilellm_rows__down"), kernel_name: Some("test_tile_stack_wan_longf_mobilellm:timed_kernel"), 
E   (The other workers' errors are in this exception's `raised`, and on stderr.)
1 failed
~~~

## Why

In src/mobilellm/rows.py, `down` zeroes rows 0 and 1 of each m_part tile on GpSimd, and act or dve then copies into row 1, columns 48 to 80, inside the zeroed elements. The wait on semaphore pool at line 87 orders the two writes. With only that line removed, the run ended in a RaceCondition on m_part0: the act copy at offset 288 waited on pe alone, while the memset covered elements 0 to 479. That isolates this wait; the runs do not isolate the other parts of the change, such as the arena plan or finishing ln_stat on act.

In these versions, the memset and the copies passed with no wait between them where their bytes were disjoint, passed with a pool wait where they overlapped, and raced where they overlapped without it.

Read before the verdict: src/common/lines.py:1-73, src/common/arena.py:1-53, src/wan/mod.py:1-80, src/wan/config.py:1-77, src/common/stream.py:1-54, src/mobilellm/attention.py:1-70, docs/trainium-docs/programming-models/02-tile.md:133-164, src/longf/rows.py:1-55.
